# Will this change to a Trainium2 kernel pass its check?

The kernel runs 3 model parts in a row (loftr, citri, dsdec) on the 8 cores of one Trainium2 chip. It is written with Tile and Bass and kept as a source tree under src/, which a build step joins into one file. The check builds it, runs it in the instruction-level simulator with the race detector on, and compares the outputs with a reference. The source before the change passes.

## The change

~~~diff
--- a/src/citri/taps.py
+++ b/src/citri/taps.py
@@ -3,12 +3,18 @@
 from src.common.sync import Section
 def diag(k, c):
     return k["diag_a" if c < 2 else "diag_b"][:, c % 2]
-def run(k):
-    with Section(k, "citri_taps", pool="ident taps diag_a diag_b") as s:
-        shape = [128, TAPS, 2, 128]
-        for c in range(HALF):
-            taps = k["taps"][:, :].rearrange("p (j h c) -> p j h c", j=TAPS, h=2)[:, :, :, c:c + 1]
-            s.pool(k.nc.gpsimd.tensor_tensor(diag(k, c).rearrange("p j (h e) -> p j h e", h=2),
-                                             k["ident"][:, :].unsqueeze(1).unsqueeze(1).to_broadcast(shape),
-                                             taps.to_broadcast(shape), ALU.mult))
+def by_pool(k, c):
+    with Section(k, f"citri_taps{c}", pool="ident taps " + ("diag_a" if c < 2 else "diag_b")) as s:
+        shape = [128, TAPS, 128]
+        for h in range(2):
+            taps = k["taps"][:, :].rearrange("p (j h c) -> p j h c", j=TAPS, h=2)[:, :, h, c:c + 1]
+            s.pool(k.nc.gpsimd.tensor_tensor(diag(k, c)[:, :, 128 * h:128 * h + 128],
+                                             k["ident"][:, :].unsqueeze(1).to_broadcast(shape), taps.to_broadcast(shape), ALU.mult))
+def by_dve(k, s, c):
+    for j in range(TAPS):
+        for h in range(2):
+            tap = 8 * j + HALF * h + c
+            m = k.nc.vector.tensor_scalar(diag(k, c)[:, j, 128 * h:128 * h + 128], k["ident"][:, :], k["taps"][:, tap:tap + 1],
+                                          None, ALU.mult)
+    return s.dve(m)
 
--- a/src/common/sync.py
+++ b/src/common/sync.py
@@ -17,6 +17,7 @@
             assert all(e in self.uses for e in ENGINES if self.count[e]), "an engine's tensors are not listed"
         return self.guard.__exit__(*error)
     def early(self, mark, names):
+        mark = (self.k.lines.get(mark[0], mark[0]), mark[1]) if isinstance(mark[0], str) else mark
         self.done.setdefault(mark, []).extend(self.k[n][:] for n in names.split())
     def _mark(self, engine, inst):
         self.count[engine] += 1
--- a/src/common/vectors.py
+++ b/src/common/vectors.py
@@ -1,6 +1,6 @@
 from src.common.arena import Slot
 from src.common.names import BF16, F32
-from src.common.sync import Section, wait
+from src.common.sync import wait
 EARLY = {"loftr_g_a": 4, "loftr_b_a": 4, "loftr_b_q": 4, "loftr_g_m": 4, "loftr_b_m": 4, "loftr_b_mup": 8}
 LATE = {"citri_g_a0": 8, "citri_b_a0": 8, "citri_b_up0": 16, "citri_b_down0": 8, "citri_b_sq0": 1, "dsdec_g_a": 16,
         "dsdec_g_m": 16, "spare": 1}
@@ -11,11 +11,11 @@
         ("citri_b_down0", 512), ("citri_b_ex0", 0), ("citri_b_ex0", 512)]
 def slots():
     return [
-        Slot("vec_rows", (128, 128), BF16, "const", 2816, "load", "taps"),
+        Slot("vec_rows", (128, 128), BF16, "const", 2816, "load", "keys"),
         Slot("tap_rows", (128, 128), BF16, "const", 3072, "load", "taps"),
         Slot("vecs", (128, FIRST), F32, "const", 3328, "load", "end"),
         Slot("vecs2", (128, COUNT - FIRST), F32, "const", 3456, "load", "end"),
-        Slot("taps", (128, TAPS), F32, "const", 3776, "load", "taps"),
+        Slot("taps", (128, TAPS), F32, "const", 3776, "load", "mlp"),
         Slot("bias", (8, 512), BF16, "const", 4160, "load", "end"),
     ]
 def of(k, name, i=0, count=1):
@@ -42,9 +42,9 @@
             for r in which]
 def taps(k):
     return [("tap_rows", k["tap_rows"][0:TAPS, :], k.ins["citri_taps0"][:, :].rearrange("j (c e) -> (j c) e", e=128))]
-def turn(k, name, rows, source, out, first, bank):
+def turn(k, s, rows, source, out, first, bank, *ready):
     nc, turned = k.nc, k.bank16(bank)
-    with Section(k, name, pe=f"{source} ident b{bank}", dve=f"{out} b{bank}") as s:
-        wait(nc.vector, s.pe(nc.tensor.transpose(turned[:, 0:rows], k[source][0:rows, :], k["ident"][0:rows, 0:rows])))
-        s.dve(nc.vector.tensor_copy(k[out][:, :], turned[:, first:rows]))
+    wait(nc.tensor, *ready)
+    wait(nc.vector, s.pe(nc.tensor.transpose(turned[:, 0:rows], k[source][0:rows, :], k["ident"][0:rows, 0:rows])))
+    return s.dve(nc.vector.tensor_copy(k[out][:, :], turned[:, first:rows]))
 
--- a/src/dsdec/cache.py
+++ b/src/dsdec/cache.py
@@ -2,10 +2,10 @@
 from src.dsdec.config import LATC, OWN_HEADS, PASTC, ROT, SEQS
 BANK = {"dve": 6, "act": 7}
 PIECES = [(b, c) for b in range(SEQS) for c in range(0, LATC, 2)] + [(b, LATC) for b in range(0, SEQS, 2)]
-def piece(k, s, i, engine, last=()):
+def piece(k, s, i, engine, last=(), bank=None):
     nc, (b, c) = k.nc, PIECES[i]
     rows = ROT if c == LATC else 128
-    ps = k.bank16(BANK[engine])[0:rows, :].rearrange("p (x s e) -> p x s e", x=2, s=PASTC)
+    ps = k.bank16(bank or BANK[engine])[0:rows, :].rearrange("p (x s e) -> p x s e", x=2, s=PASTC)
     wait(nc.tensor, *last)
     for x in range(2):
         for n in range(PASTC):
@@ -24,6 +24,7 @@
     for n, i in enumerate(numbers):
         engine = engines[n % len(engines)]
         last[engine] = piece(k, s, i, engine, last[engine])
+    return last
 def touched(numbers, engines=("act", "dve")):
     out = {"pe": {"ident"}}
     for n, i in enumerate(numbers):
--- a/src/loftr/attn_out.py
+++ b/src/loftr/attn_out.py
@@ -4,13 +4,15 @@
 from src.loftr.config import CHUNKS, ROWS, SIDE
 TILES = {"a": (0, ROWS), "b": (ROWS, SIDE)}
 BANKS = {"a": 4, "b": 5}
-def run(k, s, mixed, low, high):
-    nc, done = k.nc, {}
-    wait(nc.tensor, low, high)
+def start(k, *ready):
+    nc = k.nc
+    wait(nc.tensor, *ready)
     for t, (_, rows) in TILES.items():
         out = k.bank(BANKS[t])[0:rows, :]
         add_bias(k, out, "loftr_b_o", rows=rows)
         nc.tensor.matmul(out, k["ident"][0:rows, 0:rows], k["x" + t][0:rows, :], start=False, stop=False)
+def run(k, s, mixed, meanwhile):
+    nc, done = k.nc, {}
     for t, (first, rows) in TILES.items():
         out = k.bank(BANKS[t])[0:rows, :]
         for c in range(CHUNKS):
@@ -20,9 +22,11 @@
         done[t] = s.pe(m)
     a, b = norm_in.normed(k, s, k.bank(BANKS["a"]), k.bank(BANKS["b"])[0:SIDE, :], k["x2na"][:, :], k["x2nb"][0:SIDE, :],
                           (done["a"],), (done["b"],))
+    meanwhile()
+    h2 = norm_in.turned(k, s, k["x2na"], k["x2nb"], k["h2T"], "loftr_g_m", "loftr_b_m", (0, 1), a, b)
     for t, ready in (("a", a), ("b", b)):
         rows = TILES[t][1]
         wait(nc.scalar, ready)
-        s.act(nc.scalar.copy(k["x2" + t][0:rows, :], k.bank(BANKS[t])[0:rows, :]))
-    return norm_in.turned(k, s, k["x2na"], k["x2nb"], k["h2T"], "loftr_g_m", "loftr_b_m", (0, 1), a, b)
+        m = s.act(nc.scalar.copy(k["x2" + t][0:rows, :], k.bank(BANKS[t])[0:rows, :]))
+    return h2, m
 
--- a/src/loftr/keys.py
+++ b/src/loftr/keys.py
@@ -11,11 +11,12 @@
     for c in range(CHUNKS):
         m = k.nc.tensor.matmul(out, k["hT"][:, c, first:first + rows], weight[:, c, :], start=False, stop=c == CHUNKS - 1)
     return s.pe(m)
-def run(k, s, ready):
-    nc = k.nc
+def biases(k):
     for what, bank in BANKS.items():
         rows = TILES[what[1]][1]
         add_bias(k, k.bank(bank)[0:rows, :], "loftr_b_" + what[0], rows=rows)
+def run(k, s, ready):
+    nc = k.nc
     done = {what: project(k, s, what, ready if what == "ka" else ()) for what in BANKS}
     low, expd, key = {}, {}, {}
     for t, (_, rows) in TILES.items():
--- a/src/loftr/load.py
+++ b/src/loftr/load.py
@@ -10,7 +10,7 @@
     return [(n, k[n][:, :, :], k.ins["loftr_" + n][:, :].rearrange("(c p) n -> p c n", p=128)) for n in slots]
 def fills(k):
     nc = k.nc
-    nc.gpsimd.memset(k["sbd"][:, :, :], 0.0)
+    nc.gpsimd.memset(k["sx"][:, :, :], 0.0)
     nc.gpsimd.memset(k["vxa"][:, :, 64:65], 1.0)
     nc.gpsimd.memset(k["vxb"][:, :, 64:65], 1.0)
 
--- a/src/loftr/mix.py
+++ b/src/loftr/mix.py
@@ -1,27 +1,50 @@
 from src.common.names import ALU
 from src.common.sync import wait
-from src.loftr.config import CHUNKS, TOKENS
-DEN, NUM = (0, 1), (2, 3)
-def run(k, s, ks, low, high):
-    nc, done = k.nc, {}
-    view = {b: k.bank(b)[:, 0:2 * TOKENS].rearrange("p (c t) -> p c t", c=2) for b in DEN + NUM}
-    wait(nc.tensor, ks)
-    for banks, weight in ((DEN, "ksbd"), (NUM, "sbd")):
-        for i in range(CHUNKS):
-            m = nc.tensor.matmul(view[banks[i // 2]][:, i % 2, :], k[weight][:, i, :], k["qT"][:, i, :], start=True, stop=True)
-            if i % 2:
-                done[banks[i // 2]] = s.pe(m)
-        wait(nc.tensor, low, high)
-    v, inverse, marks = nc.vector, [], []
+from src.loftr.config import CHUNKS, HEAD, ROWS, SIDE, TOKENS
+TILES = {"a": (0, ROWS, (0, 1)), "b": (ROWS, SIDE, (2, 3))}
+DEN, TURN = 5, (6, 0)
+def denominators(k, s, ready):
+    nc, v, marks = k.nc, k.nc.vector, {}
+    wait(nc.tensor, *ready)
+    for n, (t, (first, rows, _)) in enumerate(TILES.items()):
+        for c in range(CHUNKS):
+            m = nc.tensor.matmul(k.bank(DEN)[0:rows, 8 * n + 2 * c:8 * n + 2 * c + 2], k["qT"][:, c, first:first + rows],
+                                 k["sx"][:, c, HEAD::HEAD + 1], start=True, stop=True)
+        marks[t] = s.pe(m)
+    wait(v, marks["b"])
+    for n, (t, (_, rows, _)) in enumerate(TILES.items()):
+        marks[t] = s.dve(v.tensor_scalar(k["inv"][0:rows, n, :], k.bank(DEN)[0:rows, 8 * n:8 * n + 8], 1e-6, None, ALU.add))
+    for n, (t, (_, rows, _)) in enumerate(TILES.items()):
+        wait(v, marks[t])
+        marks[t] = s.dve(v.reciprocal(k["inv"][0:rows, n, :], k["inv"][0:rows, n, :]))
+    return marks
+def run(k, s, ready, meanwhile):
+    nc, v, done = k.nc, k.nc.vector, {}
+    inverse = denominators(k, s, ready)
+    for t, (first, rows, banks) in TILES.items():
+        for c in range(CHUNKS):
+            m = nc.tensor.matmul(k.bank(banks[c // 2])[0:rows, 130 * (c % 2):130 * (c % 2) + 130], k["qT"][:, c, first:first + rows],
+                                 k["sx"][:, c, :], start=True, stop=True)
+            if c % 2:
+                done[t, c // 2] = s.pe(m)
     for half in range(2):
-        part = slice(2 * half, 2 * half + 2)
-        wait(v, done[DEN[half]])
-        m = s.dve(v.tensor_scalar(k["num"][:, part, :], view[DEN[half]], 1e-6, None, ALU.add))
-        wait(v, m)
-        inverse.append(s.dve(v.reciprocal(k["num"][:, part, :], k["num"][:, part, :])))
-    for half in range(2):
-        part = slice(2 * half, 2 * half + 2)
-        wait(v, done[NUM[half]], inverse[half])
-        marks.append(s.dve(v.tensor_tensor(k["mixT"][:, part, :], view[NUM[half]], k["num"][:, part, :], ALU.mult)))
+        for n, (t, (_, rows, banks)) in enumerate(TILES.items()):
+            num = k.bank(banks[half])[0:rows, 0:260].rearrange("p (h n) -> p h n", n=HEAD + 1)[:, :, 0:HEAD]
+            inv = k["inv"][0:rows, n, 4 * half:4 * half + 4].unsqueeze(2).to_broadcast([rows, 4, HEAD])
+            wait(v, done[t, half], inverse[t])
+            out = k["mix" + t][0:rows, 256 * half:256 * half + 256].rearrange("p (h n) -> p h n", n=HEAD)
+            done[t, half] = s.dve(v.tensor_tensor(out, num, inv, ALU.mult))
+    meanwhile()
+    marks = []
+    for half, bank in enumerate(TURN):
+        ps = k.bank16(bank)[:, 0:2 * TOKENS].rearrange("p (c t) -> p c t", c=2)
+        wait(nc.tensor, done["a", half], done["b", half])
+        for c in range(2):
+            cols = slice(256 * half + 128 * c, 256 * half + 128 * c + 128)
+            nc.tensor.transpose(ps[:, c, 0:ROWS], k["mixa"][:, cols], k["ident"][:, :])
+            m = nc.tensor.transpose(ps[:, c, ROWS:TOKENS], k["mixb"][0:SIDE, cols], k["ident"][0:SIDE, 0:SIDE])
+        m, out = s.pe(m), k["mixT"][:, 2 * half:2 * half + 2, :]
+        wait(nc.scalar if half else v, m)
+        marks.append(s.act(nc.scalar.copy(out, ps)) if half else s.dve(v.tensor_copy(out, ps)))
     return marks
 
--- a/src/loftr/mlp.py
+++ b/src/loftr/mlp.py
@@ -3,8 +3,8 @@
 from src.common.vectors import add_bias, of
 from src.loftr.attn_out import TILES
 from src.loftr.config import CHUNKS, HIDDEN, TOKENS
-UP = (2, 3, 6, 7)
-DOWN = {("a", 0): 0, ("a", 1): 1, ("b", 0): 4, ("b", 1): 5}
+UP = (2, 3, 6, 0)
+DOWN = {("a", 0): 1, ("b", 0): 4, ("a", 1): 5, ("b", 1): 7}
 def up(k, s, ready):
     nc, marks = k.nc, []
     wait(nc.tensor, *ready)
@@ -19,7 +19,8 @@
                 marks.append(s.act(nc.scalar.activation(k["hidT"][:, h, :], out[:, h % 2, :], ACT.Gelu_apprx_tanh,
                                                         bias=of(k, "loftr_b_mup", h))))
     return marks
-def biases(k):
+def biases(k, *ready):
+    wait(k.nc.tensor, *ready)
     for (t, half), bank in DOWN.items():
         rows = TILES[t][1]
         add_bias(k, k.bank(bank)[0:rows, 0:256], "loftr_b_mdown", rows=rows, cols=slice(256 * half, 256 * half + 256))
--- a/src/loftr/norm_in.py
+++ b/src/loftr/norm_in.py
@@ -24,7 +24,8 @@
         affine = turn.affine_act if c > 1 else turn.affine_dve
         marks.append(affine(k, s, out[:, c, :], views[c // 2][:, c % 2, :], of(k, gain, c), of(k, bias, c)))
     return marks[1], marks[3]
-def run(k, s):
+def run(k, s, *vectors):
     a, b = normed(k, s, k["xa"][:, :], k["xb"][0:SIDE, :], k["xna"][:, :], k["xnb"][0:SIDE, :])
+    wait(k.nc.scalar, *vectors)
     return turned(k, s, k["xna"], k["xnb"], k["hT"], "loftr_g_a", "loftr_b_a", (0, 1), a, b)
 
--- a/src/loftr/plan.py
+++ b/src/loftr/plan.py
@@ -12,8 +12,7 @@
         Slot("qT", (128, CHUNKS, TOKENS), BF16, w, 5472, "query", "mix"),
         Slot("part", (128, LAND), BF16, w, 6848, "keys", "state"),
         Slot("land_state", (128, 8, LAND), BF16, w, 7392, "load", "state"),
-        Slot("sbd", (128, CHUNKS, 128), BF16, w, 11552, "load", "mix"),
-        Slot("ksbd", (128, CHUNKS, 128), BF16, w, 12576, "state", "mix"),
+        Slot("sx", (128, CHUNKS, 130), BF16, w, 11552, "load", "mix"),
         Slot("vxa", (128, HEADS, 65), BF16, w, 13600, "load", "keys"),
         Slot("vxb", (128, HEADS, 65), BF16, w, 14656, "load", "keys"),
         Slot("ka", (128, 512), BF16, w, 15712, "keys", "keys"),
@@ -27,7 +26,9 @@
         Slot("keb", (128, 512), BF16, w, 28352, "keys", "keys"),
         Slot("qm", (128, CHUNKS, TOKENS), F32, w, 23232, "query", "query"),
         Slot("qe", (128, CHUNKS, TOKENS), BF16, w, 25984, "query", "query"),
-        Slot("num", (128, CHUNKS, TOKENS), F32, w, 23232, "mix", "mix"),
+        Slot("mixa", (128, 512), BF16, w, 23232, "mix", "mix"),
+        Slot("mixb", (128, 512), BF16, w, 24256, "mix", "mix"),
+        Slot("inv", (128, 2, HEADS), F32, w, 25280, "mix", "mix"),
         Slot("b_q1", (128, 4), F32, w, 29376, "load", "query"),
         Slot("stats", (128, 12), F32, w, 29440, "norm_in", "mlp"),
         Slot("stat_a", (128, 2), F32, w, 29504, "norm_in", "mlp"),
--- a/src/loftr/run.py
+++ b/src/loftr/run.py
@@ -1,39 +1,59 @@
-from src.citri import conv
-from src.common import warm
+from src.citri import conv, taps
+from src.common import vectors, warm
 from src.common.names import ACT
 from src.common.sync import Section
+from src.dsdec import cache
 from src.loftr import attn_out, handover, keys, mix, mlp, norm_in, query, state
 def front(k):
-    with Section(k, "loftr_front", pe="xna xnb hT ident pick bias w_k w_v ka kb vxa vxb b0 b1 b2 b3 b4 b5",
+    with Section(k, "loftr_front",
+                 pe="vec_rows tap_rows xna xnb hT ident pick bias w_k w_v ka kb vxa vxb b0 b1 b2 b3 b4 b5 b6 b7",
                  act="primed half hT vecs kma kea kmb keb vxa part b1 b4",
-                 dve="xa xb stats statsb stat_a stat_b xna xnb vecs hT kma kmb kea keb ka kb vxb part b0 b2 b3 b5",
+                 dve="xa xb stats statsb stat_a stat_b xna xnb vecs vecs2 taps hT kma kmb kea keb ka kb vxb part b0 b2 b3 b5 b6 b7",
                  pool="stat_a stat_b half") as s:
         warm.prime(k, s, ACT.Exp)
-        keys.run(k, s, norm_in.run(k, s))
+        early = vectors.turn(k, s, vectors.FIRST, "vec_rows", "vecs", 0, 7)
+        warm.spin(k, 8, bank=6)
+        ready = norm_in.run(k, s, early)
+        keys.biases(k)
+        s.early(vectors.turn(k, s, vectors.TAPS, "tap_rows", "taps", 0, 6), "taps")
+        vectors.turn(k, s, vectors.COUNT, "vec_rows", "vecs2", vectors.FIRST, 7, early)
+        keys.run(k, s, ready)
 def queries(k):
     with Section(k, "loftr_query", pe="hT w_q b2 b3", act="qm qe primed half", dve="vecs b_q1 qm qe qT b2 b3") as s:
         query.run(k, s)
         warm.prime(k, s, ACT.Gelu_apprx_tanh)
 def middle(k):
     with Section(k, "loftr_middle",
-                 pe="land_state ident ksbd sbd qT mixT w_o xa xb pick bias x2na x2nb h2T w_mup hidT w_mdown xT_lo xT_hi "
-                    "diag_a diag_b un b0 b1 b2 b3 b4 b5 b6 b7",
-                 act="sbd x2a x2b vecs h2T hidT xT_hi edges cstat un hTc vecs2 b1 b2 b3 b4 b5 b6 b7",
-                 dve="pairs ksbd sbd num mixT stats statsb stat_a stat_b x2na x2nb vecs h2T x2a x2b xT_lo edges "
+                 pe="land_state ident sx qT mixa mixb mixT xa xb pick bias x2na x2nb h2T hidT xT_lo xT_hi un lat3 lat4 lat5 "
+                    "b0 b1 b2 b3 b4 b5 b6 b7",
+                 act="sx mixT x2a x2b vecs h2T hidT xT_hi edges cstat un hTc vecs2 latT b0 b1 b2 b3 b4 b5 b6 b7",
+                 dve="sx inv mixa mixb mixT stats statsb stat_a stat_b x2na x2nb vecs h2T x2a x2b ident taps diag_a xT_lo edges "
                      "cstats cstat un hTc vecs2 b0 b1 b2 b3 b4 b5 b6 b7",
                  pool="stat_a stat_b cstat half") as s:
-        marks = state.run(k, s)
-        h2 = attn_out.run(k, s, mix.run(k, s, *marks), *marks[1:])
+        state_in = state.run(k, s)
+        pieces = []
+        def piece(*numbers, bank=None):
+            for i in numbers:
+                pieces.append(cache.piece(k, s, i, "act", pieces[-1] if pieces else (), bank))
+        mixed = mix.run(k, s, state_in, lambda: (attn_out.start(k, *state_in), piece(7)))
+        h2, x2 = attn_out.run(k, s, mixed, lambda: piece(8, 9))
         hidden = mlp.up(k, s, h2)
-        mlp.biases(k)
+        taps.by_dve(k, s, 0)
+        diag = taps.by_dve(k, s, 1)
+        mlp.biases(k, x2)
         y = {("a", 0): mlp.down(k, s, "a", 0, hidden), ("b", 0): mlp.down(k, s, "b", 0), ("a", 1): mlp.down(k, s, "a", 1)}
         _, low = handover.run(k, s, 0, y["a", 0], y["b", 0])
         y["b", 1] = mlp.down(k, s, "b", 1)
-        conv.convolve(k, s, 0, low)
+        s.early(("pe", s.count["pe"]), "w_o w_mup w_mdown")
+        conv.convolve(k, s, 0, low, diag)
         turned, high = handover.run(k, s, 1, y["a", 1], y["b", 1])
         first = conv.convolve(k, s, 1)
+        s.early(first, "diag_a")
         conv.convolve(k, s, 2, high)
-        conv.turned(k, s, *conv.normed(k, s, first, conv.convolve(k, s, 3)))
+        last = conv.convolve(k, s, 3)
+        s.early(last, "diag_b")
+        piece(10, bank=5)
+        conv.turned(k, s, *conv.normed(k, s, first, last))
         for mark in (turned, y["b", 1]):
             s.early(mark, "y0a y0b")
 
--- a/src/loftr/state.py
+++ b/src/loftr/state.py
@@ -1,23 +1,15 @@
-from src.common.names import ALU
 from src.common.sync import wait
 from src.loftr.config import CHUNKS, LAND
-BANK_STATE, BANK_KEYS = 4, 5
+BANK = 4
 def run(k, s):
-    nc, land = k.nc, k["land_state"]
-    keys = k.bank(BANK_KEYS)[:, 0:CHUNKS]
+    nc = k.nc
+    out = k.bank(BANK)[:, 0:LAND]
     for r in range(8):
-        m = nc.tensor.matmul(keys, k["ident"][:, :], land[:, r, 64::65], start=r == 0, stop=r == 7)
-    wait(nc.vector, s.pe(m))
-    ks = s.dve(nc.vector.tensor_tensor(k["ksbd"][:, :, :], keys.unsqueeze(2).to_broadcast([128, CHUNKS, 128]),
-                                       k["pairs"][:, :].unsqueeze(1).to_broadcast([128, CHUNKS, 128]), ALU.mult))
-    state = k.bank(BANK_STATE)[:, 0:LAND]
-    for r in range(8):
-        m = nc.tensor.matmul(state, k["ident"][:, :], land[:, r, :], start=r == 0, stop=r == 7)
+        m = nc.tensor.matmul(out, k["ident"][:, :], k["land_state"][:, r, :], start=r == 0, stop=r == 7)
     m = s.pe(m)
-    state = state.rearrange("p (c n) -> p c n", c=CHUNKS)
+    out = out.rearrange("p (c n) -> p c n", c=CHUNKS)
     wait(nc.scalar, m)
-    low = s.act(nc.scalar.copy(k["sbd"][0:64, :, 0:64], state[0:64, :, 0:64]))
+    low = s.act(nc.scalar.copy(k["sx"][0:64, :, 0:65], out[0:64]))
     wait(nc.vector, m)
-    high = s.dve(nc.vector.tensor_copy(k["sbd"][64:128, :, 64:128], state[64:128, :, 0:64]))
-    return ks, low, high
+    return low, s.dve(nc.vector.tensor_copy(k["sx"][64:128, :, 65:130], out[64:128]))
 
--- a/src/schedule.py
+++ b/src/schedule.py
@@ -23,14 +23,14 @@
     own, side = loftr_load.rows(k)
     k.stream.group("rows_own", nc.sync, own)
     k.stream.group("rows_side", nc.sync, side)
-    k.stream.group("vectors_early", nc.scalar, vectors.rows(k, vectors.EARLY))
-    k.stream.group("bias_early", nc.scalar, vectors.bias_rows(k, range(4)))
+    k.stream.group("vectors_early", nc.scalar, vectors.rows(k, vectors.EARLY) + vectors.bias_rows(k, range(4)))
     k.stream.group("taps", nc.scalar, vectors.taps(k))
-    k.stream.run("stream_loftr", loftr_load.weights(k, "w_k", "w_v", "w_q", "w_o"))
+    k.stream.group("vectors_late", nc.scalar, vectors.rows(k, vectors.LATE) + vectors.bias_rows(k, range(4, 8)))
+    lat = dsdec_load.cache(k)
+    k.stream.run("stream_loftr", loftr_load.weights(k, "w_k", "w_v", "w_q") + lat[0:3] + loftr_load.weights(k, "w_o") + lat[3:4])
     k.stream.group("tables", nc.sync, consts.rest(k, table) + dsdec_load.constants(k))
-    k.stream.run("stream_cache", dsdec_load.cache(k))
-    k.stream.run("stream_loftr2", loftr_load.weights(k, "w_mup", "w_mdown"))
-    k.stream.run("stream_citri", citri_load.weights(k))
+    k.stream.run("stream_loftr2", loftr_load.weights(k, "w_mup") + lat[4:6] + loftr_load.weights(k, "w_mdown"))
+    k.stream.run("stream_citri", citri_load.weights(k) + lat[6:])
     loftr_load.fills(k)
 def stacked(nc, name, rows, cols):
     return nc.dram_tensor(name, [8, rows, cols], BF16)
@@ -49,15 +49,12 @@
             last_layer(k)
 def first_layers(k):
     loads(k)
-    vectors.turn(k, "turn_early", vectors.FIRST, "vec_rows", "vecs", 0, 7)
     loftr.front(k)
+    taps.by_pool(k, 2)
     gather(k, 0, k["land_state"][:, :, :], k["part"][:, :])
-    k.stream.group("vectors_late", k.nc.scalar, vectors.rows(k, vectors.LATE) + vectors.bias_rows(k, range(4, 8)))
+    taps.by_pool(k, 3)
     loftr.queries(k)
-    vectors.turn(k, "turn_taps", vectors.TAPS, "tap_rows", "taps", 0, 5)
-    vectors.turn(k, "turn_late", vectors.COUNT, "vec_rows", "vecs2", vectors.FIRST, 5)
-    taps.run(k)
-    dsdec.turn_cache(k, "cache_a", range(0, 4))
+    dsdec.turn_cache(k, "cache_a", range(0, 7))
     loftr.middle(k)
     rows_to_first(k, 2, [(k.rows0, k["y0a"][:, :]), (k.tail0, k["y0b"][0:32, :])])
     for odd in range(2):
@@ -65,12 +62,12 @@
     rows_from_first(k, 1, k["x48"][:, :], k["y0p"][64:112, :])
     k.stream.run("stream_dsdec", dsdec_load.early(k))
     citri.hidden(k)
-    gather(k, 3, k["land_hsum"][:, :, :], k["hsum"][:, :], last=True)
+    gather(k, 3, k["land_hsum"][:, :, :], k["hsum"][:, :])
     k.stream.run("stream_late", citri_load.scale(k) + dsdec_load.late(k))
     rows_from_first(k, 4, k["y48"][:, :], k["yb"][64:112, :], last=True)
 def last_layer(k):
     dsdec.fill(k, "hT1", "msg_q", "q32", "p32")
-    dsdec.turn_cache(k, "cache_b", range(4, 15))
+    dsdec.turn_cache(k, "cache_b", range(11, 15))
     dsdec.turn_uk(k)
     dsdec.query(k)
     scatter(k, 0, k["land_q"][:, :, :], k["msg_q"][:, :, :])
~~~

## Review

The diff rewrites Section.early so that a string mark is looked up in k.lines. What do Section, early, wait and the guards do with marks and listed names in src/common/sync.py?

~~~text
$ cat -n src/common/sync.py | sed -n '1,80p'
1	ENGINES = ("pe", "act", "dve", "pool")
2	def lines(tc):
3	    return {e: tc.alloc_semaphore(f"line_{e}") for e in ENGINES}
4	class Section:
5	    def __init__(self, k, name, **uses):
6	        self.k, self.uses, self.done = k, uses, {}
7	        self.count = dict.fromkeys(ENGINES, 0)
8	        self.guard = k.tc.tile_critical(name=name, done=self.done)
9	    def __enter__(self):
10	        self.guard.__enter__()
11	        return self
12	    def __exit__(self, *error):
13	        if error[0] is None:
14	            for e, names in self.uses.items():
15	                assert self.count[e], f"{e} has no mark"
16	                self.early((self.k.lines[e], self.count[e]), names)
17	            assert all(e in self.uses for e in ENGINES if self.count[e]), "an engine's tensors are not listed"
18	        return self.guard.__exit__(*error)
19	    def early(self, mark, names):
20	        self.done.setdefault(mark, []).extend(self.k[n][:] for n in names.split())
21	    def _mark(self, engine, inst):
22	        self.count[engine] += 1
23	        inst.then_inc(self.k.lines[engine], 1)
24	        return self.k.lines[engine], self.count[engine]
25	    def pe(self, inst):
26	        return self._mark("pe", inst)
27	    def act(self, inst):
28	        return self._mark("act", inst)
29	    def dve(self, inst):
30	        return self._mark("dve", inst)
31	    def pool(self, inst):
32	        return self._mark("pool", inst)
33	def wait(engine, *marks):
34	    for sem, count in marks:
35	        engine.wait_ge(sem, count)
~~~

Section gives each listed tile to tile_critical under its engine's final count, counts restart at 0 per Section, and early adds an earlier mark. The diff moves vectors.turn and the late vec_rows and bias loads, and joins bias_early to vectors_early. How large are those tables in src/common/vectors.py, how do slots, of and rows index them, and which rows does each load fill?

~~~text
$ cat -n src/common/vectors.py | sed -n '1,50p'
1	from src.common.arena import Slot
2	from src.common.names import BF16, F32
3	from src.common.sync import Section, wait
4	EARLY = {"loftr_g_a": 4, "loftr_b_a": 4, "loftr_b_q": 4, "loftr_g_m": 4, "loftr_b_m": 4, "loftr_b_mup": 8}
5	LATE = {"citri_g_a0": 8, "citri_b_a0": 8, "citri_b_up0": 16, "citri_b_down0": 8, "citri_b_sq0": 1, "dsdec_g_a": 16,
6	        "dsdec_g_m": 16, "spare": 1}
7	ROWS = EARLY | LATE
8	FIRST, COUNT = sum(EARLY.values()), sum(ROWS.values())
9	TAPS = 11 * 8
10	BIAS = [("loftr_b_k", 0), ("loftr_b_v", 0), ("loftr_b_o", 0), ("loftr_b_mdown", 0), ("citri_b_down0", 0),
11	        ("citri_b_down0", 512), ("citri_b_ex0", 0), ("citri_b_ex0", 512)]
12	def slots():
13	    return [
14	        Slot("vec_rows", (128, 128), BF16, "const", 2816, "load", "taps"),
15	        Slot("tap_rows", (128, 128), BF16, "const", 3072, "load", "taps"),
16	        Slot("vecs", (128, FIRST), F32, "const", 3328, "load", "end"),
17	        Slot("vecs2", (128, COUNT - FIRST), F32, "const", 3456, "load", "end"),
18	        Slot("taps", (128, TAPS), F32, "const", 3776, "load", "taps"),
19	        Slot("bias", (8, 512), BF16, "const", 4160, "load", "end"),
20	    ]
21	def of(k, name, i=0, count=1):
22	    at = i
23	    for n, rows in ROWS.items():
24	        if n == name:
25	            break
26	        at += rows
27	    tile, at = ("vecs", at) if name in EARLY else ("vecs2", at - FIRST)
28	    return k[tile][:, at:at + count]
29	def add_bias(k, out, name, i=0, rows=128, cols=slice(0, 512)):
30	    r = BIAS.index((name, 512 * i))
31	    loaded = 4 if r < 4 else 8
32	    return k.nc.tensor.matmul(out, k["pick"][0:loaded, r, 0:rows], k["bias"][0:loaded, cols], start=True, stop=False)
33	def rows(k, names):
34	    out = []
35	    for name in names:
36	        at = sum(list(ROWS.values())[:list(ROWS).index(name)])
37	        source = k.ins["citri_b_sq0" if name == "spare" else name][:].rearrange("(r c) -> r c", c=128)
38	        out.append(("vec_rows", k["vec_rows"][at:at + ROWS[name], :], source))
39	    return out
40	def bias_rows(k, which):
41	    return [("bias", k["bias"][r:r + 1, :], k.ins[BIAS[r][0]][BIAS[r][1]:BIAS[r][1] + 512].rearrange("(r c) -> r c", r=1))
42	            for r in which]
43	def taps(k):
44	    return [("tap_rows", k["tap_rows"][0:TAPS, :], k.ins["citri_taps0"][:, :].rearrange("j (c e) -> (j c) e", e=128))]
45	def turn(k, name, rows, source, out, first, bank):
46	    nc, turned = k.nc, k.bank16(bank)
47	    with Section(k, name, pe=f"{source} ident b{bank}", dve=f"{out} b{bank}") as s:
48	        wait(nc.vector, s.pe(nc.tensor.transpose(turned[:, 0:rows], k[source][0:rows, :], k["ident"][0:rows, 0:rows])))
49	        s.dve(nc.vector.tensor_copy(k[out][:, :], turned[:, first:rows]))
~~~

The tables have 28 early, 102 total and 88 tap rows, and add_bias reads bias rows 0 to 3 or 0 to 7. The diff moves vectors_late before loftr.front and rearranges weight and cache loads among the stream runs. Where are the stream, its group and run methods and Slot defined, and where is k.lines used across src?

~~~text
$ grep -rnE 'class |def (group|run|touched|turn_cache|cache|slots|prime|spin|half|pick|fill|bank|bank16|__getitem__)\(|k\.lines|tile_critical|PHASES|Arena\(' src
src/citri/pool.py:6:def run(k, s):
src/citri/plan.py:4:def slots():
src/citri/taps.py:6:def run(k):
src/schedule.py:18:def slots():
src/schedule.py:39:def run(k):
src/common/sync.py:4:class Section:
src/common/sync.py:8:        self.guard = k.tc.tile_critical(name=name, done=self.done)
src/common/sync.py:16:                self.early((self.k.lines[e], self.count[e]), names)
src/common/sync.py:23:        inst.then_inc(self.k.lines[engine], 1)
src/common/sync.py:24:        return self.k.lines[engine], self.count[engine]
src/common/warm.py:2:def spin(k, count, bank=7):
src/common/warm.py:6:def prime(k, s, func):
src/common/arena.py:17:class Slot:
src/common/arena.py:50:class Memory:
src/common/arena.py:60:    def __getitem__(self, name):
src/common/stream.py:2:class Stream:
src/common/stream.py:6:    def run(self, name, loads):
src/common/stream.py:9:        with k.tc.tile_critical(name=name, done=done):
src/common/stream.py:18:    def group(self, name, engine, loads):
src/common/stream.py:21:        with k.tc.tile_critical(name=name, done=done):
src/common/consts.py:7:def slots():
src/common/vectors.py:12:def slots():
src/common/kernel.py:4:class Kernel:
src/common/kernel.py:11:    def __getitem__(self, name):
src/common/kernel.py:15:    def bank(self, i):
src/common/kernel.py:18:    def bank16(self, i):
src/loftr/mix.py:5:def run(k, s, ks, low, high):
src/loftr/handover.py:5:def run(k, s, half, *ready):
src/loftr/query.py:5:def run(k, s):
src/loftr/norm_in.py:27:def run(k, s):
src/loftr/state.py:5:def run(k, s):
src/loftr/plan.py:4:def slots():
src/loftr/attn_out.py:7:def run(k, s, mixed, low, high):
src/loftr/keys.py:14:def run(k, s, ready):
src/build.py:43:class Module:
src/build.py:112:            self.edit(n.lineno, line.index(n.name.encode(), line.index(b"class " if isinstance(n, ast.ClassDef) else b"def ", n.col_offset) + 4), n.name, self.prefix + n.name)
src/dsdec/fresh.py:8:def run(k, s):
src/dsdec/absorb.py:7:def fill(k, s, *names):
src/dsdec/absorb.py:10:def run(k, s, query, root):
src/dsdec/project.py:22:def run(k, s, halves):
(46 lines in all)
~~~

The grep located Stream.group and Stream.run in src/common/stream.py, both opening tile_critical with a done table. Since vectors_early and bias_early become one group and vectors_late moves ahead of loftr.front, how do group and run count semaphore increments and what does each release?

~~~text
$ cat -n src/common/stream.py | sed -n '1,60p'
1	RING = 8
2	class Stream:
3	    def __init__(self, k):
4	        self.k, self.next = k, 0
5	        self.ring = [k.tc.alloc_semaphore(f"stream_{i}") for i in range(RING)]
6	    def run(self, name, loads):
7	        k, engine = self.k, self.k.nc.sync
8	        done, count = {}, {}
9	        with k.tc.tile_critical(name=name, done=done):
10	            for slot, out, source in loads:
11	                sem = self.ring[self.next % RING]
12	                self.next += 1
13	                if sem.name in count:
14	                    engine.wait_ge(sem, count[sem.name])
15	                engine.dma_start(out=out, in_=source).then_inc(sem, 16)
16	                count[sem.name] = count.get(sem.name, 0) + 16
17	                done.setdefault((sem, count[sem.name]), []).append(k[slot][:])
18	    def group(self, name, engine, loads):
19	        k, done = self.k, {}
20	        sem = k.tc.alloc_semaphore(name)
21	        with k.tc.tile_critical(name=name, done=done):
22	            for _, out, source in loads:
23	                engine.dma_start(out=out, in_=source).then_inc(sem, 16)
24	            done[sem, 16 * len(loads)] = [k[slot][:] for slot in dict.fromkeys(load[0] for load in loads)]
~~~

The grep also located Slot and Memory in src/common/arena.py, on which the changed lifetimes of taps, vec_rows, sx, mixa, mixb and inv depend. How are slots checked for overlap there?

~~~text
$ cat -n src/common/arena.py | sed -n '1,80p'
1	from dataclasses import dataclass
2	from concourse import mybir
3	from src.common.names import F32, KB
4	REGIONS = {
5	    "const": 7 * KB + 512,
6	    "work": 32 * KB,
7	    "wa": 32 * KB,
8	    "latn": 27 * KB,
9	    "latt": 30 * KB,
10	    "cup": 32 * KB,
11	    "cdown": 32 * KB,
12	    "gate": 4 * KB,
13	    "diag": 11 * KB,
14	}
15	BANKS = 8
16	@dataclass(frozen=True)
17	class Slot:
18	    name: str
19	    shape: tuple
20	    dtype: object
21	    region: str
22	    at: int
23	    first: str
24	    last: str
25	    @property
26	    def nbytes(self):
27	        n = 4 if self.dtype == F32 else 2
28	        for d in self.shape[1:]:
29	            n *= d
30	        return -(-n // 32) * 32
31	def starts():
32	    out, at = {}, 0
33	    for name, size in REGIONS.items():
34	        out[name] = at
35	        at += size
36	    return out, at
37	def check(slots, order):
38	    base, total = starts()
39	    when = {name: i for i, name in enumerate(order)}
40	    spans = []
41	    for s in slots:
42	        assert s.at % 32 == 0 and s.at + s.nbytes <= REGIONS[s.region], f"{s.name} leaves region {s.region}"
43	        lo = base[s.region] + s.at
44	        spans.append((lo, lo + s.nbytes, when[s.first], when[s.last], s.name))
45	    for i, a in enumerate(spans):
46	        for b in spans[:i]:
47	            clash = a[0] < b[1] and b[0] < a[1] and a[2] <= b[3] and b[2] <= a[3]
48	            assert not clash, f"{a[4]} and {b[4]} share bytes while both are live"
49	    return base, total
50	class Memory:
51	    def __init__(self, nc, slots, order):
52	        base, total = check(slots, order)
53	        low = -(-nc._sbuf_addr_for_side("left") // 32) * 32
54	        nc.alloc_sbuf_tensor("arena", [128, total], mybir.dt.uint8)
55	        self.slots = {s.name: s for s in slots}
56	        assert len(self.slots) == len(slots), "two slots have one name"
57	        self.tensors = {s.name: nc.alloc_sbuf_tensor_at(s.name, list(s.shape), s.dtype, offset=low + base[s.region] + s.at)
58	                        for s in slots}
59	        self.banks = [nc.alloc_psum_tensor(f"bank{i}", [128, 512], F32) for i in range(BANKS)]
60	    def __getitem__(self, name):
61	        return self.tensors[name]
~~~

The diff reorders loads, the cache turns and the sections in src/schedule.py. What is the order of sections and of transfers there before the change, up to line 80, so that the new order can be set beside it?

~~~text
$ cat -n src/schedule.py | sed -n '1,80p'
1	from src.citri import load as citri_load
2	from src.citri import plan as citri_plan
3	from src.citri import run as citri
4	from src.citri import taps
5	from src.common import consts, vectors
6	from src.common.exchange import gather, open_links, rows_from_first, rows_to_first, scatter
7	from src.common.names import BF16
8	from src.common.stream import Stream
9	from src.dsdec import load as dsdec_load
10	from src.dsdec import plan as dsdec_plan
11	from src.dsdec import run as dsdec
12	from src.loftr import load as loftr_load
13	from src.loftr import plan as loftr_plan
14	from src.loftr import run as loftr
15	ORDER = ["load", "norm_in", "keys", "cache", "query", "taps", "state", "mix", "attn_out", "mlp", "handover", "conv", "uk", "uk_out",
16	         "up", "down", "pool", "kept", "project", "absorb", "fresh", "scores", "context", "citri_out", "y1_out", "mix_d", "merge",
17	         "ffn_up", "ffn_down", "end"]
18	def slots():
19	    return consts.slots() + vectors.slots() + loftr_plan.slots() + citri_plan.slots() + dsdec_plan.slots()
20	def loads(k):
21	    nc, table = k.nc, consts.tables(k.nc)
22	    consts.load_cast(k, table)
23	    own, side = loftr_load.rows(k)
24	    k.stream.group("rows_own", nc.sync, own)
25	    k.stream.group("rows_side", nc.sync, side)
26	    k.stream.group("vectors_early", nc.scalar, vectors.rows(k, vectors.EARLY))
27	    k.stream.group("bias_early", nc.scalar, vectors.bias_rows(k, range(4)))
28	    k.stream.group("taps", nc.scalar, vectors.taps(k))
29	    k.stream.run("stream_loftr", loftr_load.weights(k, "w_k", "w_v", "w_q", "w_o"))
30	    k.stream.group("tables", nc.sync, consts.rest(k, table) + dsdec_load.constants(k))
31	    k.stream.run("stream_cache", dsdec_load.cache(k))
32	    k.stream.run("stream_loftr2", loftr_load.weights(k, "w_mup", "w_mdown"))
33	    k.stream.run("stream_citri", citri_load.weights(k))
34	    loftr_load.fills(k)
35	def stacked(nc, name, rows, cols):
36	    return nc.dram_tensor(name, [8, rows, cols], BF16)
37	def store(k, out, landing):
38	    k.nc.sync.dma_start(out=out, in_=landing, cond=k.rank < 1)
39	def run(k):
40	    with k.tc.manual_schedule():
41	        k.stream = Stream(k)
42	        k.rows0, k.tail0 = stacked(k.nc, "y0_rows", 128, 512), stacked(k.nc, "y0_tail", 32, 512)
43	        k.rows1 = stacked(k.nc, "y1_rows", 128, 1024)
44	        landings = [k["land_state"][:], k["land_hsum"][:], k["x48"][:], k["y48"][:], k.rows0[:], k.tail0[:]]
45	        with open_links(k, landings, 5) as k.links:
46	            first_layers(k)
47	        landings = [k[n][:] for n in ("land_q", "land_c", "land_m", "land_x", "land_h", "land_y")] + [k.rows1[:]]
48	        with open_links(k, landings, 7) as k.links:
49	            last_layer(k)
50	def first_layers(k):
51	    loads(k)
52	    vectors.turn(k, "turn_early", vectors.FIRST, "vec_rows", "vecs", 0, 7)
53	    loftr.front(k)
54	    gather(k, 0, k["land_state"][:, :, :], k["part"][:, :])
55	    k.stream.group("vectors_late", k.nc.scalar, vectors.rows(k, vectors.LATE) + vectors.bias_rows(k, range(4, 8)))
56	    loftr.queries(k)
57	    vectors.turn(k, "turn_taps", vectors.TAPS, "tap_rows", "taps", 0, 5)
58	    vectors.turn(k, "turn_late", vectors.COUNT, "vec_rows", "vecs2", vectors.FIRST, 5)
59	    taps.run(k)
60	    dsdec.turn_cache(k, "cache_a", range(0, 4))
61	    loftr.middle(k)
62	    rows_to_first(k, 2, [(k.rows0, k["y0a"][:, :]), (k.tail0, k["y0b"][0:32, :])])
63	    for odd in range(2):
64	        k.nc.sync.dma_start(out=k["y0p"][64 * odd:64 * odd + 64, :], in_=k["y0a"][odd::2, :])
65	    rows_from_first(k, 1, k["x48"][:, :], k["y0p"][64:112, :])
66	    k.stream.run("stream_dsdec", dsdec_load.early(k))
67	    citri.hidden(k)
68	    gather(k, 3, k["land_hsum"][:, :, :], k["hsum"][:, :], last=True)
69	    k.stream.run("stream_late", citri_load.scale(k) + dsdec_load.late(k))
70	    rows_from_first(k, 4, k["y48"][:, :], k["yb"][64:112, :], last=True)
71	def last_layer(k):
72	    dsdec.fill(k, "hT1", "msg_q", "q32", "p32")
73	    dsdec.turn_cache(k, "cache_b", range(4, 15))
74	    dsdec.turn_uk(k)
75	    dsdec.query(k)
76	    scatter(k, 0, k["land_q"][:, :, :], k["msg_q"][:, :, :])
77	    dsdec.fill(k, "xs", "mixTd", "hidTd")
78	    k.stream.run("stream_last", dsdec_load.last(k))
79	    store(k, k.outs[0][0:1024, :], k.rows0[:, :, :].rearrange("r p f -> (r p) f"))
80	    store(k, k.outs[0][1024:1280, :], k.tail0[:, :, :].rearrange("r p f -> (r p) f"))
~~~

The stream lines showed one semaphore per group; arena showed an assert against slots that share bytes while both are live, and no wait; schedule gave the order up to its line 80. Open: in the diff mix.DEN is bank 5, read by DVE, while attn_out.start restarts bank 5 through add_bias (vectors.py:32) after waiting for state_in alone; also DVE order on vecs, late row loads, conv banks. What do docs say the race detector orders in PSUM and within an engine?

~~~text
$ grep -rnE 'race detect|[Rr]ace|in order|program order|same engine|happens.before' docs
(library or docs, not printed)
~~~

That result did not show it; it listed docs/SKILL.md line 168, which points to programming-models/02-tile.md for ordering and critical sections. Taking the bank 5 hazard, whose writer and reader stand in the diff, what do the pages under docs/trainium-docs/programming-models say about critical sections and ordering that a manual wait must supply?

~~~text
$ grep -rnE 'race detector|detect_race|tile_critical.*(wait|order|done)|completes? in order|own (earlier|previous) instruction' docs/trainium-docs/programming-models
(library or docs, not printed)
~~~

The grep pointed to 02-tile.md line 118: Tile puts no waits of its own between the instructions of one critical section's body, even on a single engine, so bank 5 depends on written waits. Lines 118 to 160 describe done= and entry waits. Do they order vectors_late after vectors_early on the shared vec_rows and bias, and make loftr_front wait for both loads?

~~~text
$ cat -n docs/trainium-docs/programming-models/02-tile.md | sed -n '112,170p'
(library or docs, not printed)
~~~

02-tile.md lines 153 and 169: with done=, Tile holds an instruction of a body until what came earlier on its tensors has finished, while ordering within the body is left to the kernel. Does lib/concourse show whether the simulator's race detector covers PSUM, and at what granularity?

~~~text
$ grep -rnE '[Rr]ace.?[Dd]etect.*([Pp][Ss][Uu][Mm]|vector clock|happens|order)|class .*Race|def .*race|[Vv]ector.?clock|PSUM.*\brace|\brace.*PSUM' lib/concourse
(library or docs, not printed)
~~~

The grep pointed to race_detector.pyi lines 41 to 54 and 112, where PsumBankConflict derives from RaceCondition. DVE reads DEN bank 5 while attn_out.start rewrites it on PE. How does that stub describe a PSUM access pair without a wait?

~~~text
$ cat -n lib/concourse/race_detector.pyi | sed -n '36,114p'
(library or docs, not printed)
~~~

The stub's lines 44 to 49 say that two engines on one PSUM bank within one quadrant and with nothing ordering them are a conflict, even where bytes differ. DEN and attn_out.BANKS["b"] are both 5. Does bank in src/common/kernel.py map the number straight to a PSUM bank and add no wait around nc.tensor?

~~~text
$ cat -n src/common/kernel.py | sed -n '1,40p'
1	from src.common import sync
2	from src.common.arena import BANKS, Memory
3	from src.common.names import BF16
4	class Kernel:
5	    def __init__(self, tc, ins, outs, slots, order):
6	        self.tc, self.nc = tc, tc.nc
7	        self.ins, self.outs = ins, outs
8	        self.mem = Memory(tc.nc, slots, order)
9	        self.lines = sync.lines(tc)
10	        self.rank = tc.nc.partition_id()
11	    def __getitem__(self, name):
12	        if len(name) == 2 and name[0] == "b" and name[1].isdigit():
13	            return self.mem.banks[int(name[1])]
14	        return self.mem[name]
15	    def bank(self, i):
16	        assert i < BANKS
17	        return self.mem.banks[i][:]
18	    def bank16(self, i):
19	        return self.mem.banks[i][:].bitcast(BF16)
~~~

kernel.py lines 15 to 19 map the bank number straight to a PSUM tensor and add no wait. The bank 5 hazard therefore stands open on the printed lines. Unread, and so still open, are the order of DVE's vecs reads in norm_in and the banks in conv, handover and the cache pieces. Does the check report the bank 5 conflict?

## Verdict

1. The change puts loftr's denominators in bank 5 (mix.DEN) and calls attn_out.start from mix.run's meanwhile; attn_out.BANKS["b"] is also 5.
2. Before, mix.run made PE wait for ks, which followed DVE's read of the key sums in bank 5, before attn_out wrote there; the old denominators lay in banks 0 and 1.
3. Now PE writes bank 5, marks it and goes on to the numerators without waiting for DVE. DVE's two tensor_scalar instructions in denominators read bank 5. PE enters attn_out.start after waiting for state_in alone, whose ACT and DVE marks precede those reads, and add_bias (vectors.py:32, start=True) rewrites the first SIDE rows of bank 5. PE's first wait on later DVE marks stands in the transpose loop, after meanwhile.
4. kernel.py:15-17 adds no wait, and 02-tile.md lines 118 and 169 leave order inside the section to the kernel. race_detector.pyi:44-49 counts such a pair as a conflict even without shared bytes. This hazard likely fires.
5. vectors_early and vectors_late fill disjoint rows of vec_rows and bias, add_bias reads rows 0 to 3 for the early biases, and with done= Tile holds a body's instruction until what came earlier on its tensors has finished (02-tile.md:153): taken as closed.
6. Open, and weighed as lesser: DVE's vecs reads in norm_in, and the banks of conv, handover and cache pieces, which were not read.

Forecast: data race.

## The check

~~~text
tile_stack_loftr_citri_dsdec.py: 47 modules, 1623 lines
E   concourse.bass_interp.WorkerRaceCondition: Worker process crashed during simulation: 1 (exit code 1), 2 (exit code 1), 3 (exit code 1), 4 (exit code 1), 5 (exit code 1), 6 (exit code 1), 7 (exit code 1), 8 (exit code 1)
E   Worker 1 raised bass_rust.PsumBankConflict: PSUM bank conflict (core 0): PE WRITE(bank5) and the earlier DVE READ(bank5) both use PSUM bank 5, partitions 0-31, and nothing orders them: the earlier instruction is DVE instruction #36 and engine PE is only synchronized with DVE instructions through #34. Two engines may not access one 2048-byte PSUM bank within the same 32-partition quadrant at the same time, reads included and whether or not their bytes overlap (here partitions 0-41 on DVE and 0-41 on PE): the bank is one single-ported RAM per partition and the hardware does not arbitrate. On trn2 the NEFF runs to completion and NRT reports TRAINIUM_NC_ERROR_TYPE_PSUM_COLLISION (NRT_EXEC_COMPLETED_WITH_ERR, code 1004), a colliding read can return corrupted data and a colliding Activation or DVE write is mostly dropped; measured for every pairing of a PE write, an Activation read or write and a DVE read or write in one block, clean across quadrants and across banks. Order the two with a semaphore wait, or put them on different banks. (neuron-cc's scheduler fences such pairs, in a pas
E   Prior Instruction I-668 : DVE TensorScalarPtr out=[dt.float32@timed_kernel/inv_134_set+8:[[16, 42], [1, 8]]] in=[dt.float32@bank5_set+8:[[512, 42], [1, 8]], 0.000001] op0=AluOpType.add reverse0=False op1=AluOpType.bypass reverse1=False apply_transpose=False is_tensor_scalar_addr=False is_scalar_tensor_tensor=False is_tensor_tensor_scan=False negate_second_output=False  update:S[line_dve]++1 layer=timed_kernel
E   Current Instruction I-697 :  PE Matmult out=[dt.float32@bank5_set:[[512, 42], [1, 512]]] in=[dt.bfloat16@timed_kernel/bias_109_set:[[512, 4], [1, 512]], dt.bfloat16@timed_kernel/pick_96_set+256:[[1024, 4], [1, 42]]] start_tensor_calc=True stop_tensor_calc=False tile_size=(32, 64) tile_position=(0, 0)  layer=timed_kernel
E   Prior READ AP: PhysicalAccessPattern(ap=[[512, 42], [1, 8]], offset=8, dtype=dt.float32, dynamic_ap_info=None, memref='bank5', memsetref='bank5_set', shape_register=None, bass_ap=None)
E   Current WRITE AP: PhysicalAccessPattern(ap=[[512, 42], [1, 512]], offset=0, dtype=dt.float32, dynamic_ap_info=None, memref='bank5', memsetref='bank5_set', shape_register=None, bass_ap=None)
E   Prior Instruction Traceback:
E     File "test_sim_stack_loftr_citri_dsdec.py", line 1161, in test_tile_stack_loftr_citri_dsdec
E       _rtest()
E     File "test_sim_stack_loftr_citri_dsdec.py", line 867, in test_tile_stack_loftr_citri_dsdec
E       _ret = tile_stack_loftr_citri_dsdec_kernel(tc, ins, outs)
E     File "src/main.py:17, in tile_stack_loftr_citri_dsdec_kernel
E       schedule__run(common_kernel__Kernel(tc, ins, outs, schedule__slots(), schedule__ORDER))
E     File "src/schedule.py:46, in schedule__run
E       schedule__first_layers(k)
E     File "src/schedule.py:58, in schedule__first_layers
E       loftr_run__middle(k)
E     File "src/loftr/run.py:38, in loftr_run__middle
E       mixed = loftr_mix__run(k, s, state_in, lambda: (loftr_attn_out__start(k, *state_in), piece(7)))
E     File "src/loftr/mix.py:23, in loftr_mix__run
E       inverse = loftr_mix__denominators(k, s, ready)
E     File "src/loftr/mix.py:16, in loftr_mix__denominators
E       marks[t] = s.dve(v.tensor_scalar(k["inv"][0:rows, n, :], k.bank(loftr_mix__DEN)[0:rows, 8 * n:8 * n + 8], 1e-6, None, common_names__ALU.add))
E   Current Instruction Traceback:
E     File "test_sim_stack_loftr_citri_dsdec.py", line 1161, in test_tile_stack_loftr_citri_dsdec
E       _rtest()
E     File "test_sim_stack_loftr_citri_dsdec.py", line 867, in test_tile_stack_loftr_citri_dsdec
E       _ret = tile_stack_loftr_citri_dsdec_kernel(tc, ins, outs)
E     File "src/main.py:17, in tile_stack_loftr_citri_dsdec_kernel
E       schedule__run(common_kernel__Kernel(tc, ins, outs, schedule__slots(), schedule__ORDER))
E     File "src/schedule.py:46, in schedule__run
E       schedule__first_layers(k)
E     File "src/schedule.py:58, in schedule__first_layers
E       loftr_run__middle(k)
E     File "src/loftr/run.py:38, in loftr_run__middle
E       mixed = loftr_mix__run(k, s, state_in, lambda: (loftr_attn_out__start(k, *state_in), piece(7)))
E     File "src/loftr/mix.py:37, in loftr_mix__run
E       meanwhile()
E     File "src/loftr/run.py:38, in <lambda>
E       mixed = loftr_mix__run(k, s, state_in, lambda: (loftr_attn_out__start(k, *state_in), piece(7)))
...
E       common_vectors__add_bias(k, out, "loftr_b_o", rows=rows)
E     File "src/common/vectors.py:32, in common_vectors__add_bias
E       return k.nc.tensor.matmul(out, k["pick"][0:loaded, r, 0:rows], k["bias"][0:loaded, cols], start=True, stop=False)
E   (The other workers' errors are in this exception's `raised`, and on stderr.)
1 failed
~~~

## Finding the cause

The check confirmed it: PE's add_bias write of bank 5 is unordered with DVE instruction 36, mix.py line 16, while PE is synchronized through 34. A bank whose next PE writer already waits for DVE after those reads would cost no wait. Which waits stand before each bank's next PE write in the changed src/loftr/mix.py?

~~~text
$ cat -n src/loftr/mix.py | sed -n '1,55p'
1	from src.common.names import ALU
2	from src.common.sync import wait
3	from src.loftr.config import CHUNKS, HEAD, ROWS, SIDE, TOKENS
4	TILES = {"a": (0, ROWS, (0, 1)), "b": (ROWS, SIDE, (2, 3))}
5	DEN, TURN = 5, (6, 0)
6	def denominators(k, s, ready):
7	    nc, v, marks = k.nc, k.nc.vector, {}
8	    wait(nc.tensor, *ready)
9	    for n, (t, (first, rows, _)) in enumerate(TILES.items()):
10	        for c in range(CHUNKS):
11	            m = nc.tensor.matmul(k.bank(DEN)[0:rows, 8 * n + 2 * c:8 * n + 2 * c + 2], k["qT"][:, c, first:first + rows],
12	                                 k["sx"][:, c, HEAD::HEAD + 1], start=True, stop=True)
13	        marks[t] = s.pe(m)
14	    wait(v, marks["b"])
15	    for n, (t, (_, rows, _)) in enumerate(TILES.items()):
16	        marks[t] = s.dve(v.tensor_scalar(k["inv"][0:rows, n, :], k.bank(DEN)[0:rows, 8 * n:8 * n + 8], 1e-6, None, ALU.add))
17	    for n, (t, (_, rows, _)) in enumerate(TILES.items()):
18	        wait(v, marks[t])
19	        marks[t] = s.dve(v.reciprocal(k["inv"][0:rows, n, :], k["inv"][0:rows, n, :]))
20	    return marks
21	def run(k, s, ready, meanwhile):
22	    nc, v, done = k.nc, k.nc.vector, {}
23	    inverse = denominators(k, s, ready)
24	    for t, (first, rows, banks) in TILES.items():
25	        for c in range(CHUNKS):
26	            m = nc.tensor.matmul(k.bank(banks[c // 2])[0:rows, 130 * (c % 2):130 * (c % 2) + 130], k["qT"][:, c, first:first + rows],
27	                                 k["sx"][:, c, :], start=True, stop=True)
28	            if c % 2:
29	                done[t, c // 2] = s.pe(m)
30	    for half in range(2):
31	        for n, (t, (_, rows, banks)) in enumerate(TILES.items()):
32	            num = k.bank(banks[half])[0:rows, 0:260].rearrange("p (h n) -> p h n", n=HEAD + 1)[:, :, 0:HEAD]
33	            inv = k["inv"][0:rows, n, 4 * half:4 * half + 4].unsqueeze(2).to_broadcast([rows, 4, HEAD])
34	            wait(v, done[t, half], inverse[t])
35	            out = k["mix" + t][0:rows, 256 * half:256 * half + 256].rearrange("p (h n) -> p h n", n=HEAD)
36	            done[t, half] = s.dve(v.tensor_tensor(out, num, inv, ALU.mult))
37	    meanwhile()
38	    marks = []
39	    for half, bank in enumerate(TURN):
40	        ps = k.bank16(bank)[:, 0:2 * TOKENS].rearrange("p (c t) -> p c t", c=2)
41	        wait(nc.tensor, done["a", half], done["b", half])
42	        for c in range(2):
43	            cols = slice(256 * half + 128 * c, 256 * half + 128 * c + 128)
44	            nc.tensor.transpose(ps[:, c, 0:ROWS], k["mixa"][:, cols], k["ident"][:, :])
45	            m = nc.tensor.transpose(ps[:, c, ROWS:TOKENS], k["mixb"][0:SIDE, cols], k["ident"][0:SIDE, 0:SIDE])
46	        m, out = s.pe(m), k["mixT"][:, 2 * half:2 * half + 2, :]
47	        wait(nc.scalar if half else v, m)
48	        marks.append(s.act(nc.scalar.copy(out, ps)) if half else s.dve(v.tensor_copy(out, ps)))
49	    return marks
~~~

Bank 6 is the bank of the first transpose in TURN, according to the change, and cache piece 7 runs between the denominators and that transpose. Which bank does each piece write and read in the changed src/dsdec/cache.py?

~~~text
$ cat -n src/dsdec/cache.py | sed -n '1,50p'
1	from src.common.sync import wait
2	from src.dsdec.config import LATC, OWN_HEADS, PASTC, ROT, SEQS
3	BANK = {"dve": 6, "act": 7}
4	PIECES = [(b, c) for b in range(SEQS) for c in range(0, LATC, 2)] + [(b, LATC) for b in range(0, SEQS, 2)]
5	def piece(k, s, i, engine, last=(), bank=None):
6	    nc, (b, c) = k.nc, PIECES[i]
7	    rows = ROT if c == LATC else 128
8	    ps = k.bank16(bank or BANK[engine])[0:rows, :].rearrange("p (x s e) -> p x s e", x=2, s=PASTC)
9	    wait(nc.tensor, *last)
10	    for x in range(2):
11	        for n in range(PASTC):
12	            source = k["rot"][:, b + x, n, :] if c == LATC else k[f"lat{b}"][:, n, 128 * (c + x):128 * (c + x) + 128]
13	            m = nc.tensor.transpose(ps[:, x, n, :], source, k["ident"][:, :])
14	    m = s.pe(m)
15	    out = k["rotT"][:, b:b + 2, :] if c == LATC else k["latT"][:, b, c:c + 2, :]
16	    ps = ps.rearrange("p x s e -> p x (s e)")
17	    if engine == "act":
18	        wait(nc.scalar, m)
19	        return (s.act(nc.scalar.copy(out, ps)),)
20	    wait(nc.vector, m)
21	    return (s.dve(nc.vector.tensor_copy(out, ps)),)
22	def pieces(k, s, numbers, engines=("act", "dve")):
23	    last = dict.fromkeys(engines, ())
24	    for n, i in enumerate(numbers):
25	        engine = engines[n % len(engines)]
26	        last[engine] = piece(k, s, i, engine, last[engine])
27	    return last
28	def touched(numbers, engines=("act", "dve")):
29	    out = {"pe": {"ident"}}
30	    for n, i in enumerate(numbers):
31	        (b, c), engine = PIECES[i], engines[n % len(engines)]
32	        out["pe"] |= {"rot" if c == LATC else f"lat{b}", f"b{BANK[engine]}"}
33	        out.setdefault(engine, set()).update({"rotT" if c == LATC else "latT", f"b{BANK[engine]}"})
34	    return {engine: " ".join(sorted(names)) for engine, names in out.items()}
35	def keys_up(k, s):
36	    nc, marks = k.nc, []
37	    for h in range(OWN_HEADS):
38	        ps = k.bank16(BANK["act"] - h)[:, 0:512]
39	        for c in range(LATC):
40	            m = nc.tensor.transpose(ps[:, 128 * c:128 * c + 128], k["w_uk"][:, c, h, :], k["ident"][:, :])
41	        marks.append(s.pe(m))
42	    wait(nc.scalar, marks[1])
43	    s.act(nc.scalar.copy(k["ukT"][:, 0, :], k.bank16(BANK["act"])[:, 0:512]))
44	    wait(nc.vector, marks[1])
45	    s.dve(nc.vector.tensor_copy(k["ukT"][:, 1, :], k.bank16(BANK["act"] - 1)[:, 0:512]))
~~~

mix.py line 34 waits for inverse before each done mark, and line 41 makes PE wait for those marks before the transposes into bank 6; cache.py line 3 and run's act pieces put pieces 7 to 9 in bank 7. Bank 6 thus has a covering wait before its rewrite. Does moving the denominators to bank 6 pass the check?

The message names a PsumBankConflict: PE's write of bank 5 (vectors.py line 32, called from attn_out.start) against DVE instruction 36's read of bank 5 (mix.py line 16, the tile b denominators). PE was synchronized with DVE only through instruction 34. The change set mix.DEN to 5, which is also attn_out.BANKS["b"], and starts the attention output in meanwhile (mix.py line 37) after waiting for state_in only; state_in's DVE mark precedes both reads at line 16. PE's first wait for later DVE marks is line 41, after that write. With DEN at 6, the next PE write to that bank is the first transpose, behind line 41's wait for done, which line 34 puts after inverse and thus after the reads at line 16. The early start stays.

~~~diff
--- a/src/loftr/mix.py
+++ b/src/loftr/mix.py
@@ -2,7 +2,7 @@
 from src.common.sync import wait
 from src.loftr.config import CHUNKS, HEAD, ROWS, SIDE, TOKENS
 TILES = {"a": (0, ROWS, (0, 1)), "b": (ROWS, SIDE, (2, 3))}
-DEN, TURN = 5, (6, 0)
+DEN, TURN = 6, (6, 0)
 def denominators(k, s, ready):
     nc, v, marks = k.nc, k.nc.vector, {}
     wait(nc.tensor, *ready)
~~~

The bank 5 conflict should disappear, since the denominators no longer share a bank with attn_out.start and bank 6 is rewritten behind the wait at mix.py line 41. The kernel likely passes; the banks in conv and handover were not read, so a second conflict there remains possible.

~~~text
tile_stack_loftr_citri_dsdec.py: 47 modules, 1623 lines
Relative error of output 0 in the simulator: 2.714e-03
Relative error of output 1 in the simulator: 3.326e-03
Relative error of output 2 in the simulator: 4.638e-03
1 passed
~~~

## Why

The change places the denominators in bank 5 (DEN in src/loftr/mix.py), which is also attn_out.BANKS["b"]. DVE reads that bank at mix.py line 16. In meanwhile at line 37, attn_out.start makes PE wait for state_in, whose DVE mark precedes those reads, and add_bias (src/common/vectors.py line 32) then rewrites bank 5. The check reported PsumBankConflict: the read was DVE instruction 36, while PE was synchronized through 34. With DEN at 6 as the sole further edit, the kernel passed; there the first transposes rewrite the bank behind the wait at line 41.

In these runs, PE's rewrite of the bank of the key sums (before the change) or of the denominators (after it) held behind a wait for a DVE mark not earlier than DVE's read (ks, or done with DEN at 6), and failed behind an earlier DVE mark alone (state_in).

Read before the verdict: src/common/sync.py:1-80, src/common/vectors.py:1-50, src/common/stream.py:1-60, src/common/arena.py:1-80, src/schedule.py:1-80, docs/trainium-docs/programming-models/02-tile.md:112-170, lib/concourse/race_detector.pyi:36-114, src/common/kernel.py:1-40.
